# Will this change to a Trainium2 kernel pass its check?

The kernel runs 3 model parts in a row (dcn, ernie, nllbd) on the 8 cores of one Trainium2 chip. It is written with Tile and Bass and kept as a source tree under src/, which a build step joins into one file. The check builds it, runs it in the instruction-level simulator with the race detector on, and compares the outputs with a reference. The source before the change passes.

## The change

~~~diff
--- a/src/common/consts.py
+++ b/src/common/consts.py
@@ -36,12 +36,15 @@
         self.n_cols = col
     def buffers(self, first, last):
         return [(f"{self.layer}.vrows", (len(self.names), self.width), BF, first, last), (f"{self.layer}.vcols", (P, self.n_cols), F32, first, last)]
-    def load(self, st, engine):
+    def load(self, st, engine=None):
         rows = st.t[f"{self.layer}.vrows"] = st.arena.sb(f"{self.layer}.vrows")
         if len({m for *_, m in self.names}) > 1:
             st.nc.vector.memset(rows[:], 0.0)
-        for r, (name, first, m) in enumerate(self.names):
-            engine.dma_start(out=rows[r:r + 1, :m * P], in_=st.ins[name][first:first + m * P].unsqueeze(0))
+        dmas = [(rows[r:r + 1, :m * P], st.ins[name][first:first + m * P].unsqueeze(0)) for r, (name, first, m) in enumerate(self.names)]
+        if engine is None:
+            st.stream.small(rows, dmas)
+        for dst, src in dmas if engine else ():
+            engine.dma_start(out=dst, in_=src)
     def turn(self, st, banks, in_bf=None):
         rows, cols = st.t[f"{self.layer}.vrows"], st.arena.sb(f"{self.layer}.vcols")
         n_vec, r = len(self.names), 0
--- a/src/common/stream.py
+++ b/src/common/stream.py
@@ -39,6 +39,7 @@
     def __init__(self, st):
         self.st, self.t, self.waiting = st, BEGIN, []
         self.ring = [st.tc.alloc_semaphore(f"stream{i}") for i in range(RING)]
+        self.smalls, self.small_sem = [], st.tc.alloc_semaphore("stream_small")
     def add(self, stage, loads, slices=SPARING):
         for load in loads:
             if load.first == stage:
@@ -52,9 +53,16 @@
                 n *= d
             self.t = max(self.t, self.st.lanes.t) + n / BYTES_PER_NS
         self.st.lanes.events[f"w:{name}"] = self.t
+    def small(self, tile, dmas):
+        self.smalls.append((tile, dmas))
     def run(self, window=RING):
         nc, done, i = self.st.nc, {}, 0
         with self.st.tc.tile_critical(name="stream", done=done):
+            n_small = sum(len(dmas) for _, dmas in self.smalls)
+            for tile, dmas in self.smalls:
+                for dst, src in dmas:
+                    nc.sync.dma_start(out=dst, in_=src).then_inc(self.small_sem, DMA_INC)
+                done.setdefault((self.small_sem, DMA_INC * n_small), []).append(tile)
             for tile, dmas in self.waiting:
                 reached = {}
                 for dst, src in dmas:
@@ -66,5 +74,5 @@
                     i += 1
                 for lane, value in reached.items():
                     done.setdefault((self.ring[lane], value), []).append(tile)
-        self.waiting = []
+        self.waiting, self.smalls = [], []
 
--- a/src/ernie/tables.py
+++ b/src/ernie/tables.py
@@ -5,15 +5,14 @@
 from src.ernie.config import SCALE, VECTORS
 def start(st):
     nc, csn = st.nc, st.arena.sb("ernie.csn")
-    for i, name in enumerate(("ernie_cos", "ernie_sin")):
-        quarters = st.ins[name].rearrange("(jj jp q) e -> jp q jj e", jp=2, q=QUARTER)
-        for jp in (0, 1):
-            nc.sync.dma_start(out=csn[jp * BLOCK:(jp + 1) * BLOCK, i, :, :], in_=quarters[jp][bass.ds(st.pair * BLOCK, BLOCK), :, :])
+    quarters = [st.ins[name].rearrange("(jj jp q) e -> jp q jj e", jp=2, q=QUARTER) for name in ("ernie_cos", "ernie_sin")]
+    st.stream.small(csn, [(csn[jp * BLOCK:(jp + 1) * BLOCK, i, :, :], quarters[i][jp][bass.ds(st.pair * BLOCK, BLOCK), :, :])
+                          for i in (0, 1) for jp in (0, 1)])
     rows = np.arange(3 * P).reshape(3, P).T % BLOCK
     table = np.stack([rows + r // 2 * BLOCK for r in range(CORES)]).astype(np.float32)
     last_key = nc.inline_tensor(table.reshape(CORES * P, 3), name="ernie_last_key")
     thr = st.arena.sb("ernie.thr")
-    nc.sync.dma_start(out=thr[:], in_=last_key[bass.ds(st.pid * P, P), :])
+    st.stream.small(thr, [(thr[:], last_key[bass.ds(st.pid * P, P), :])])
     key = st.t["ernie.key"] = st.arena.sb("ernie.key")
     nc.gpsimd.iota(key[:], pattern=[[BLOCK, QUARTERS], [1, BLOCK]], base=0, channel_multiplier=0, allow_small_or_imprecise_dtypes=True)
     st.t["ernie.csn"], st.t["ernie.thr"] = csn, thr
--- a/src/nllbd/ffn.py
+++ b/src/nllbd/ffn.py
@@ -6,8 +6,7 @@
 def start(st):
     rows = st.arena.sb("nllbd.brow")
     first = st.pid // HT * HALF + st.pid % HT
-    for i, w in enumerate(ROWS):
-        st.nc.sync.dma_start(out=rows[:, i:i + 1], in_=st.ins[f"nllbd_b_{w}"][bass.ds(first, P, step=HT)].unsqueeze(1))
+    st.stream.small(rows, [(rows[:, i:i + 1], st.ins[f"nllbd_b_{w}"][bass.ds(first, P, step=HT)].unsqueeze(1)) for i, w in enumerate(ROWS)])
     st.t["nllbd.brow"] = rows
 def project(st, wide, small, i, which, xs, event):
     nc, w = st.nc, st.t[f"nllbd_w_{which}"]
--- a/src/schedule.py
+++ b/src/schedule.py
@@ -53,10 +53,10 @@
     st.stream.add("start", dcn.LOADS)
     st.stream.run()
     tables.start(st)
-    ERNIE_VECTORS.load(st, st.nc.sync)
+    ERNIE_VECTORS.load(st)
     st.stream.add("start", ernie.LOADS[:3])
     st.stream.run()
-    NLLBD_VECTORS.load(st, st.nc.sync)
+    NLLBD_VECTORS.load(st)
     ffn.start(st)
     memory.start(st)
     st.stream.add("start", nllbd.LOADS)
~~~

## Review

The diff adds a method small and a semaphore stream_small to src/common/stream.py, with one count for many tiles. This look, from that hunk, asks how run issues transfers, what the critical section and its done map contain, and what the ring semaphores count.

~~~text
$ cat -n src/common/stream.py | sed -n '1,75p'
1	from dataclasses import dataclass
2	from concourse import bass, mybir
3	from src.common.config import BF, P
4	BYTES_PER_NS = 180.0
5	BEGIN = 4000.0
6	RING = 6
7	SPARING = (slice(0, 108), slice(108, P))
8	DMA_INC = 16
9	@dataclass(frozen=True)
10	class Load:
11	    name: str
12	    k_tiles: int
13	    cols: int
14	    first: str
15	    last: str
16	    halves: str = "own"
17	    tiled: bool = False
18	    @property
19	    def buffer(self):
20	        return (self.name, (P, self.k_tiles, self.cols), BF, self.first, self.last)
21	    def dmas(self, st, tile, slices):
22	        src, out = st.ins[self.name], []
23	        n_half = 2 if self.halves else 1
24	        kt = self.k_tiles // n_half
25	        for h in range(n_half):
26	            rows = src[h * kt * P:(h + 1) * kt * P, :]
27	            if self.halves == "own":
28	                c = st.side if h == 0 else 1 - st.side
29	                rows = src[bass.ds(c * (kt * P), kt * P), :]
30	            to = tile[:, h * kt:(h + 1) * kt, :]
31	            if self.tiled:
32	                rows = rows.rearrange("(k p) c -> p k c", p=P)
33	                out += [(to[s, k, :], rows[s, k, :]) for k in range(kt) for s in slices]
34	            else:
35	                rows = rows.rearrange("(p k) c -> p k c", p=P)
36	                out += [(to[s, :, :], rows[s, :, :]) for s in slices]
37	        return out
38	class Stream:
39	    def __init__(self, st):
40	        self.st, self.t, self.waiting = st, BEGIN, []
41	        self.ring = [st.tc.alloc_semaphore(f"stream{i}") for i in range(RING)]
42	    def add(self, stage, loads, slices=SPARING):
43	        for load in loads:
44	            if load.first == stage:
45	                tile = self.st.t[load.name] = self.st.arena.sb(load.name)
46	                self.take(load.name, tile, load.dmas(self.st, tile, slices))
47	    def take(self, name, tile, dmas):
48	        self.waiting.append((tile, dmas))
49	        for dst, _ in dmas:
50	            n = mybir.dt.size(dst.dtype)
51	            for d in dst.shape:
52	                n *= d
53	            self.t = max(self.t, self.st.lanes.t) + n / BYTES_PER_NS
54	        self.st.lanes.events[f"w:{name}"] = self.t
55	    def run(self, window=RING):
56	        nc, done, i = self.st.nc, {}, 0
57	        with self.st.tc.tile_critical(name="stream", done=done):
58	            for tile, dmas in self.waiting:
59	                reached = {}
60	                for dst, src in dmas:
61	                    sem, turn = self.ring[i % window], i // window
62	                    if turn:
63	                        nc.sync.wait_ge(sem, DMA_INC * turn)
64	                    nc.sync.dma_start(out=dst, in_=src).then_inc(sem, DMA_INC)
65	                    reached[i % window] = DMA_INC * (turn + 1)
66	                    i += 1
67	                for lane, value in reached.items():
68	                    done.setdefault((self.ring[lane], value), []).append(tile)
69	        self.waiting = []
~~~

Lines 56 to 68 restart i at 0 in each run while reusing the ring semaphores, so counts depend on what the critical section does between runs. Following the hunk in src/schedule.py: how many runs exist, and which loads stand before each one?

~~~text
$ cat -n src/schedule.py | sed -n '1,80p'
1	from src.common import consts, exchange, rsqrt
2	from src.common.arena import Arena, Banks
3	from src.common.config import BF, D, QUARTERS
4	from src.common.consts import Consts, warm_up
5	from src.common.lanes import Lanes
6	from src.common.stream import Stream
7	from src.common.timed import Timed
8	from src.dcn import cross, deep, load, norm
9	from src.dcn import out as dcn_out
10	from src.dcn import plan as dcn
11	from src.dcn.config import VECTORS as DCN_VECTORS
12	from src.ernie import attention, enter, mlp, oproj, qkv, tables
13	from src.ernie import out as ernie_out
14	from src.ernie import plan as ernie
15	from src.ernie.config import VECTORS as ERNIE_VECTORS
16	from src.nllbd import attention as nllbd_attention
17	from src.nllbd import ffn, fold, memory
18	from src.nllbd import plan as nllbd
19	from src.nllbd.config import VECTORS as NLLBD_VECTORS
20	ORDER = ["first", "start", dcn.STAGE, "qkv", "attn", "end", "last"]
21	LOADS = [*dcn.LOADS, *ernie.LOADS, *nllbd.LOADS]
22	SHARED = [*dcn.SHARED, *ernie.SHARED, *nllbd.SHARED]
23	BUFFERS = [*consts.BUFFERS, *rsqrt.BUFFERS, *dcn.BUFFERS, *ernie.BUFFERS, *nllbd.BUFFERS, *SHARED, *(load.buffer for load in LOADS)]
24	SLOTS = dcn.SLOTS + ernie.SLOTS + nllbd.SLOTS
25	def run(st):
26	    tc, nc = st.tc, st.nc
27	    st.pid = nc.partition_id()
28	    st.pair, st.side = st.pid // 2, st.pid % 2
29	    st.lanes = Lanes()
30	    st.nc = nc = Timed(nc, st.lanes)
31	    st.lanes.patience = dict.fromkeys(("x1p", "x2p", "h1p0", "h1p4", "h2p", "kv"), 2500)
32	    y0 = nc.dram_tensor("y0_staged", [1024, D], BF)[:, :]
33	    y1 = nc.dram_tensor("y1_staged", [768, D], BF)[:, :]
34	    with tc.sbuf_pool(name="arena", bufs=1) as sbuf, tc.psum_pool(name="banks", bufs=1) as psum, tc.manual_schedule():
35	        st.arena = Arena(tc, sbuf, psum, BUFFERS, ORDER)
36	        st.stream = Stream(st)
37	        st.consts = Consts(st)
38	        load.start(st)
39	        loads(st)
40	        shared = []
41	        for name, *_ in SHARED:
42	            st.t[name] = st.arena.sb(name)
43	            shared.append(st.t[name])
44	        nllbd.reuse(st)
45	        with exchange.open_exchange(tc, [*shared, y0, y1], SLOTS, st.lanes) as ex:
46	            st.ex = ex
47	            first(st)
48	            lanes(st, y0, y1)
49	            st.lanes.run()
50	            print("LANES", int(st.lanes.t), sorted((int(v), k) for k, v in st.lanes.events.items()))
51	def loads(st):
52	    DCN_VECTORS.load(st, st.nc.gpsimd)
53	    st.stream.add("start", dcn.LOADS)
54	    st.stream.run()
55	    tables.start(st)
56	    ERNIE_VECTORS.load(st, st.nc.sync)
57	    st.stream.add("start", ernie.LOADS[:3])
58	    st.stream.run()
59	    NLLBD_VECTORS.load(st, st.nc.sync)
60	    ffn.start(st)
61	    memory.start(st)
62	    st.stream.add("start", nllbd.LOADS)
63	    st.stream.add("start", ernie.LOADS[3:])
64	    st.stream.run()
65	def first(st):
66	    warm_up(st, 7, 36)
67	    rsqrt.constants(st)
68	    nllbd_attention.start(st)
69	    load.turn(st, Banks(st.arena, (0, 1)))
70	    st.lanes.t = st.lanes.tau = 12000
71	def lanes(st, y0, y1):
72	    bank = lambda *b: Banks(st.arena, b)
73	    st.lanes.add(1, cross.lane(st, bank(0, 1), bank(6, 7)))
74	    st.lanes.add(2, norm.lane(st, bank(6, 7)))
75	    st.lanes.add(3, deep.lane(st, bank(2, 3, 4, 5)))
76	    st.lanes.add(5, tables.lane(st, bank(6, 7)))
77	    st.lanes.add(0, later_loads(st))
78	    st.lanes.add(1, ernie_lane(st, bank))
79	    st.lanes.add(0, nllbd_lane(st, bank))
80	    st.lanes.add(3, dcn_out.lane(st, bank(7), y0))
~~~

schedule.py lines 54, 58 and 64 give three runs in loads, and small queues feed the second and third. From line 57 of stream.py: where is tile_critical implemented, and where are done and manual_schedule handled in the libraries?

~~~text
$ grep -rnE 'tile_critical|manual_schedule|done\b.*=|alloc_semaphore' lib/concourse
(library or docs, not printed)
~~~

The grep is about the library side of the critical section. From the consts.py hunk: which engine writes the rows tile before the transfers, what reads it in turn, and which region does each transfer fill?

~~~text
$ cat -n src/common/consts.py | sed -n '1,75p'
1	from concourse.masks import make_identity
2	from src.common.config import ACT, BF, F32, P, tile_cols
3	BUFFERS = [
4	    ("k.ident", (P, P), BF, "first", "last"),
5	    ("k.identf", (P, P), F32, "first", "last"),
6	    ("k.onesf", (P, P), F32, "first", "last"),
7	    ("k.mean_half", (P, P), BF, "first", "last"),
8	    ("k.mean_full", (P, P), BF, "first", "last"),
9	    ("k.mean_col", (P, 1), BF, "first", "last"),
10	]
11	class Consts:
12	    def __init__(self, st):
13	        nc, sb = st.nc, st.arena.sb
14	        self.mean_half = sb("k.mean_half")
15	        nc.vector.memset(self.mean_half[:], 1.0 / 512)
16	        self.ident = sb("k.ident")
17	        make_identity(nc, self.ident[:])
18	        self.mean_full = sb("k.mean_full")
19	        nc.vector.memset(self.mean_full[:], 1.0 / 1024)
20	        self.identf, self.onesf, self.mean_col = sb("k.identf"), sb("k.onesf"), sb("k.mean_col")
21	        nc.gpsimd.tensor_copy(out=self.identf[:], in_=self.ident[:])
22	        nc.vector.memset(self.onesf[:], 1.0)
23	        nc.vector.memset(self.mean_col[:], 1.0 / 512)
24	def warm_up(st, bank, n):
25	    st.nc.scalar.activation(out=st.consts.onesf[:1, :1], in_=st.consts.onesf[:1, :1], func=ACT.Exp, scale=0.0)
26	    ps = st.arena.ps(bank, [P, P], F32, "warm")
27	    for i in range(n):
28	        st.nc.tensor.matmul(ps[:], lhsT=st.consts.mean_half[:], rhs=st.consts.mean_half[:], start=True, stop=True)
29	class Vectors:
30	    def __init__(self, layer, names):
31	        self.layer, self.names, self.at, col = layer, names, {}, 0
32	        self.width = max(m for *_, m in names) * P
33	        for name, first, m in names:
34	            self.at[name, first] = (col, m)
35	            col += m
36	        self.n_cols = col
37	    def buffers(self, first, last):
38	        return [(f"{self.layer}.vrows", (len(self.names), self.width), BF, first, last), (f"{self.layer}.vcols", (P, self.n_cols), F32, first, last)]
39	    def load(self, st, engine):
40	        rows = st.t[f"{self.layer}.vrows"] = st.arena.sb(f"{self.layer}.vrows")
41	        if len({m for *_, m in self.names}) > 1:
42	            st.nc.vector.memset(rows[:], 0.0)
43	        for r, (name, first, m) in enumerate(self.names):
44	            engine.dma_start(out=rows[r:r + 1, :m * P], in_=st.ins[name][first:first + m * P].unsqueeze(0))
45	    def turn(self, st, banks, in_bf=None):
46	        rows, cols = st.t[f"{self.layer}.vrows"], st.arena.sb(f"{self.layer}.vcols")
47	        n_vec, r = len(self.names), 0
48	        if in_bf:
49	            st.t[in_bf] = st.arena.sb(in_bf)
50	        for m in dict.fromkeys(m for *_, m in self.names):
51	            n = sum(x[2] == m for x in self.names)
52	            ps = banks.take([P, m, n_vec + n_vec % 2], BF, "vec")
53	            for i in range(m):
54	                st.turn(ps[:, i, :n_vec], rows[:, tile_cols(i, m)])
55	            c0 = self.at[self.names[r][:2]][0]
56	            for out in [cols] + ([st.t[in_bf]] if in_bf else []):
57	                st.nc.vector.tensor_copy(out=out[:, c0:c0 + n * m].rearrange("p (v i) -> p i v", i=m), in_=ps[:, :, r:r + n])
58	            r += n
59	        st.t[f"{self.layer}.vcols"] = cols
60	    def cols(self, st, name, first=0):
61	        c, m = self.at[name, first]
62	        return st.t[f"{self.layer}.vcols"][:, c:c + m]
63	    def col(self, st, name, i=0, first=0):
64	        return self.cols(st, name, first)[:, i:i + 1]
~~~

The grep pointed to tile_rust.pyi lines 849 to 854 for tile_critical with done. In consts.py, lines 41 to 44 memset rows on vector before the transfers when widths differ. What does the stub say of counts, several tiles under one key, reuse of a semaphore in a later section, and waits on entry?

~~~text
$ cat -n lib/concourse/tile_rust.pyi | sed -n '846,925p'
(library or docs, not printed)
~~~

The stub lines 849 to 855 give only the signature and do not answer on counts, reuse or entry waits. Do the docs describe done, its values, and a semaphore shared by sections?

~~~text
$ grep -rnE 'done=|`done`|tile_critical.*(semaphore|clear|wait)|(semaphore|sem).*tile_critical' docs
(library or docs, not printed)
~~~

The docs grep answered: 02-tile.md lines 135 to 160 cover done, its values counted from section entry, and sections that share a semaphore. What exactly is allowed for values, partial counts, memory dependencies at entry, and increments that overlap between sections?

~~~text
$ cat -n docs/trainium-docs/programming-models/02-tile.md | sed -n '116,170p'
(library or docs, not printed)
~~~

02-tile.md lines 147 to 161 answered: values count from section entry, sections may share a semaphore, and the body must add its largest listed value. One open hazard is a reader traced before the section that now writes it. Who names brow, vrows, csn, thr, stream.run, take or memory.start?

~~~text
$ grep -rnE 'brow|vrows|ernie\.csn|"ernie\.thr|stream\.(run|take|add|small)|VECTORS\.(turn|load|buffers)|alloc_semaphore|def start|VECTORS = ' src
src/ernie/config.py:11:VECTORS = Vectors("ernie", [("ernie_g_a", 0, HT), ("ernie_g_m", 0, HT)])
src/ernie/tables.py:6:def start(st):
src/ernie/tables.py:7:    nc, csn = st.nc, st.arena.sb("ernie.csn")
src/ernie/tables.py:15:    thr = st.arena.sb("ernie.thr")
src/ernie/tables.py:19:    st.t["ernie.csn"], st.t["ernie.thr"] = csn, thr
src/ernie/tables.py:21:    sb, csn, vec = st.arena.sb, st.t["ernie.csn"], st.nc.vector
src/ernie/tables.py:22:    csx, mask, key, thr = sb("ernie.csx"), sb("ernie.mask"), st.t["ernie.key"], st.t["ernie.thr"]
src/ernie/tables.py:48:    VECTORS.turn(st, banks)
src/ernie/plan.py:39:    ("ernie.csn", (2 * BLOCK, 2, 2, 64), BF, "start", "dcn"),
src/ernie/plan.py:43:    ("ernie.thr", (P, 3), F32, "start", "dcn"),
src/ernie/plan.py:58:] + VECTORS.buffers("start", "end")
src/ernie/oproj.py:6:def start(st):
src/nllbd/config.py:11:VECTORS = Vectors("nllbd", [(f"nllbd_{v}_{n}", h * HALF, HT) for n in "acm" for v in "gb" for h in (0, 1)] + [("nllbd_b_up", 0, UP)]
src/nllbd/plan.py:39:    ("nllbd.brow", (P, len(ROWS)), BF, "start", "end"),
src/nllbd/plan.py:44:] + VECTORS.buffers("start", "end")
src/nllbd/memory.py:8:    st.stream.take(f"nllbd.memn{m}", rows, [(rows[s, :], src[s, :]) for s in SPARING])
src/nllbd/memory.py:9:def start(st):
src/nllbd/memory.py:17:    VECTORS.turn(st, banks, "nllbd.bf")
src/nllbd/memory.py:19:    nc.vector.tensor_copy(out=st.t["nllbd.bown"][:], in_=st.t["nllbd.brow"][:])
src/nllbd/memory.py:26:            st.stream.run()
src/nllbd/attention.py:7:def start(st):
src/nllbd/ffn.py:6:def start(st):
src/nllbd/ffn.py:7:    rows = st.arena.sb("nllbd.brow")
src/nllbd/ffn.py:11:    st.t["nllbd.brow"] = rows
src/schedule.py:52:    DCN_VECTORS.load(st, st.nc.gpsimd)
src/schedule.py:53:    st.stream.add("start", dcn.LOADS)
src/schedule.py:54:    st.stream.run()
src/schedule.py:56:    ERNIE_VECTORS.load(st, st.nc.sync)
src/schedule.py:57:    st.stream.add("start", ernie.LOADS[:3])
src/schedule.py:58:    st.stream.run()
src/schedule.py:59:    NLLBD_VECTORS.load(st, st.nc.sync)
src/schedule.py:62:    st.stream.add("start", nllbd.LOADS)
src/schedule.py:63:    st.stream.add("start", ernie.LOADS[3:])
src/schedule.py:64:    st.stream.run()
src/schedule.py:111:    st.stream.add("qkv", ernie.LOADS)
src/schedule.py:112:    st.stream.add("qkv", nllbd.LOADS)
src/schedule.py:113:    st.stream.run()
src/schedule.py:115:    st.stream.add("end", nllbd.LOADS)
src/schedule.py:116:    st.stream.run()
src/dcn/cross.py:16:            VECTORS.turn(st, side)
(47 lines in all)
~~~

The grep answered: the nllbd vrows and brow are read in src/nllbd/memory.py lines 17 and 19, and line 26 holds another stream.run. From that file: does memory.start read brow or vrows, and in which position does it call take?

~~~text
$ cat -n src/nllbd/memory.py | sed -n '1,60p'
1	from src.common.config import ACT, BF, F32, HALF, HT, P, tile_cols
2	from src.common.linear import linear
3	from src.common.stream import SPARING
4	from src.nllbd.config import E, FT, MEM, VECTORS
5	def take(st, m):
6	    rows = st.t[f"nllbd.memn{m}"] = st.arena.sb(f"nllbd.memn{m % 2}")
7	    src = st.ins["nllbd_mem"][m * P:(m + 1) * P, :]
8	    st.stream.take(f"nllbd.memn{m}", rows, [(rows[s, :], src[s, :]) for s in SPARING])
9	def start(st):
10	    ck = st.t["nllbd.ck"] = st.arena.sb("nllbd.ck")
11	    st.nc.gpsimd.memset(ck[:], 0.0)
12	    take(st, 0)
13	    take(st, 1)
14	def lane(st, banks):
15	    nc, sb = st.nc, st.arena.sb
16	    yield "shared"
17	    VECTORS.turn(st, banks, "nllbd.bf")
18	    st.t["nllbd.bown"] = sb("nllbd.bown")
19	    nc.vector.tensor_copy(out=st.t["nllbd.bown"][:], in_=st.t["nllbd.brow"][:])
20	    yield None
21	    st.lanes.signal("vectors")
22	    memt, ck, cv = sb("nllbd.memt"), st.t["nllbd.ck"], sb("nllbd.cv")
23	    for m in range(MEM // P):
24	        if m == 2:
25	            take(st, m)
26	            st.stream.run()
27	        yield f"w:nllbd.memn{m}"
28	        ps = banks.take([P, FT, P], BF, "mem")
29	        for k in range(FT):
30	            st.turn(ps[:, k, :], st.t[f"nllbd.memn{m}"][:, tile_cols(k % HT, HT, k // HT * HALF)])
31	        nc.scalar.copy(out=memt[:, :, m * P:(m + 1) * P], in_=ps[:])
32	        yield None
33	    yield "w:nllbd_w_cv"
34	    wk, wv = st.t["nllbd_w_ck"], st.t["nllbd_w_cv"]
35	    def keys(n0, ps):
36	        for hd in range(2):
37	            rows = slice(hd * E, (hd + 1) * E)
38	            nc.scalar.activation(out=ck[rows, hd, :], in_=ps[rows, 0, :], func=ACT.Identity, bias=VECTORS.col(st, "nllbd_b_ck")[rows, :], scale=1.0)
39	    yield from linear(st, banks, 1, range(FT), lambda k, n: wk[:, k, :], lambda k: memt[:, k, :], MEM, keys, name="ck")
40	    ps = banks.take([P, MEM // P, P], F32, "cv")
41	    for m in range(MEM // P):
42	        for k in range(FT):
43	            st.mm(ps[:, m, :], memt[:, k, m * P:(m + 1) * P], wv[:, k, :], m == 0 and k == 0, k == FT - 1)
44	    nc.vector.tensor_copy(out=cv[:], in_=ps[:])
45	    st.t["nllbd.cv"] = cv
46	    st.lanes.signal("mem")
~~~

memory.py lines 9 to 13 only memset ck and take two tiles, and lines 17 and 19 read vrows and brow in a lane, after loads. Open: how tiles share bytes. From schedule.py line 2 and each sb call: how does Arena place csn, thr, vrows and brow, and does it use pool tiles or names shared by placement?

~~~text
$ cat -n src/common/arena.py | sed -n '1,75p'
1	import math
2	from concourse import mybir
3	BANKS, BANK_BYTES = 8, 2048
4	SBUF_BYTES = 212_480
5	ALIGN = 64
6	def size_of(shape, dtype):
7	    return -(-math.prod(shape[1:]) * mybir.dt.size(dtype) // ALIGN) * ALIGN
8	def pack(buffers, order):
9	    at = {stage: i for i, stage in enumerate(order)}
10	    spans = [(at[first], at[last], size_of(shape, dtype), name) for name, shape, dtype, first, last in buffers]
11	    placed, offsets = [], {}
12	    for a, b, size, name in sorted(spans, key=lambda s: (s[0] - s[1], -s[2])):
13	        place = 0
14	        for lo, hi in sorted((o, o + n) for x, y, n, o in placed if not (y < a or b < x)):
15	            if place + size <= lo:
16	                break
17	            place = max(place, hi)
18	        placed.append((a, b, size, place))
19	        offsets[name] = place
20	        assert place + size <= SBUF_BYTES, f"SBUF plan: {name} ends at {place + size}"
21	    return offsets
22	class Arena:
23	    def __init__(self, tc, sbuf, psum, buffers, order):
24	        self.tc, self.sbuf, self.psum = tc, sbuf, psum
25	        self.offsets = pack(buffers, order)
26	        self.shapes = {b[0]: (b[1], b[2]) for b in buffers}
27	        self.count = 0
28	    def sb(self, name):
29	        shape, dtype = self.shapes[name]
30	        tag = name.replace(".", "_")
31	        return self.sbuf.tile(list(shape), dtype, name=tag, tag=tag, offset=self.offsets[name])
32	    def ps(self, bank, shape, dtype, name="ps"):
33	        assert math.prod(shape[1:]) * mybir.dt.size(dtype) <= (BANKS - bank) * BANK_BYTES
34	        self.count += 1
35	        tag = f"{name}_{self.count}"
36	        return self.psum.tile(list(shape), dtype, name=tag, tag=tag, offset=bank * BANK_BYTES)
37	class Banks:
38	    def __init__(self, arena, banks):
39	        self.arena, self.banks, self.at = arena, list(banks), 0
40	    def take(self, shape, dtype, name="acc"):
41	        bank = self.banks[self.at % len(self.banks)]
42	        self.at += 1
43	        return self.arena.ps(bank, shape, dtype, name)
~~~

arena.py lines 28 to 31 answered: sb asks the pool for a tile at a packed offset, and the change edits neither BUFFERS nor stages. Open: the semaphore ceiling and several transfers in flight on one semaphore. Do the docs limit the value, the outstanding transfers, or the increment of a transfer?

~~~text
$ grep -rnE '(semaphore|increment).*(maximum|overflow|32767|65535|at most|saturat)|(outstanding|in flight).*(DMA|dma_start|semaphore)|then_inc.*(16|multiple)|DMA.*(each|adds|increments?).* 16\b' docs/trainium-docs
(library or docs, not printed)
~~~

The docs grep answered in part: 05-dma-engines.md line 152 says that when two transfers in flight share a semaphore, a wait for a count below their total can pass before the earlier one has fully landed; the one ceiling its lines show on a total is GpSimd's 65,535. From the grep on csn and thr: where does src/ernie/tables.py read them, and does start touch them before the section?

~~~text
$ cat -n src/ernie/tables.py | sed -n '1,56p'
1	import numpy as np
2	from concourse import bass
3	from src.common.config import ALU, BF, BLOCK, CORES, P, QUARTER, QUARTERS
4	from src.common.softmax import BIG
5	from src.ernie.config import SCALE, VECTORS
6	def start(st):
7	    nc, csn = st.nc, st.arena.sb("ernie.csn")
8	    for i, name in enumerate(("ernie_cos", "ernie_sin")):
9	        quarters = st.ins[name].rearrange("(jj jp q) e -> jp q jj e", jp=2, q=QUARTER)
10	        for jp in (0, 1):
11	            nc.sync.dma_start(out=csn[jp * BLOCK:(jp + 1) * BLOCK, i, :, :], in_=quarters[jp][bass.ds(st.pair * BLOCK, BLOCK), :, :])
12	    rows = np.arange(3 * P).reshape(3, P).T % BLOCK
13	    table = np.stack([rows + r // 2 * BLOCK for r in range(CORES)]).astype(np.float32)
14	    last_key = nc.inline_tensor(table.reshape(CORES * P, 3), name="ernie_last_key")
15	    thr = st.arena.sb("ernie.thr")
16	    nc.sync.dma_start(out=thr[:], in_=last_key[bass.ds(st.pid * P, P), :])
17	    key = st.t["ernie.key"] = st.arena.sb("ernie.key")
18	    nc.gpsimd.iota(key[:], pattern=[[BLOCK, QUARTERS], [1, BLOCK]], base=0, channel_multiplier=0, allow_small_or_imprecise_dtypes=True)
19	    st.t["ernie.csn"], st.t["ernie.thr"] = csn, thr
20	def prepare(st):
21	    sb, csn, vec = st.arena.sb, st.t["ernie.csn"], st.nc.vector
22	    csx, mask, key, thr = sb("ernie.csx"), sb("ernie.mask"), st.t["ernie.key"], st.t["ernie.thr"]
23	    swap = st.t["ernie.swap"] = sb("ernie.swap")
24	    by_pair = lambda x: x[:].rearrange("p (f two) -> p f two", two=2)
25	    for a, b in ((0, 1), (1, 0)):
26	        vec.tensor_copy(out=by_pair(swap)[:, :, a], in_=by_pair(st.consts.ident)[:, :, b])
27	    pairs = csx[:].rearrange("t i j (f two) -> t i j f two", two=2)
28	    vec.tensor_copy(out=pairs[:, :, :, :, 1], in_=csn[:])
29	    vec.tensor_copy(out=pairs[:, 0, :, :, 0], in_=csn[:, 0, :, :])
30	    vec.tensor_scalar(out=pairs[:, 1, :, :, 0], in0=csn[:, 1, :, :], scalar1=-1.0, scalar2=None, op0=ALU.mult)
31	    for rt in range(3):
32	        vec.tensor_scalar(out=mask[:, rt, :, :], in0=key[:], scalar1=thr[:, rt:rt + 1], scalar2=BIG, op0=ALU.is_gt, op1=ALU.mult)
33	    st.t["ernie.csx"], st.t["ernie.mask"] = csx, mask
34	def lane(st, banks):
35	    yield "x3"
36	    prepare(st)
37	    yield None
38	    nc, csx, cs, n = st.nc, st.t["ernie.csx"], st.arena.sb("ernie.cs"), 2 * BLOCK
39	    ps = banks.take([P, 2, 2, n], BF, "tables")
40	    for i in (0, 1):
41	        for jj in (0, 1):
42	            st.turn(ps[:, i, jj, :], csx[:, i, jj, :])
43	    flat = ps[:].rearrange("p i j t -> p i (j t)")
44	    nc.vector.tensor_copy(out=cs[:, 0:2, :], in_=flat)
45	    nc.vector.tensor_scalar(out=cs[:, 2:4, :], in0=flat, scalar1=SCALE, scalar2=None, op0=ALU.mult)
46	    st.t["ernie.cs"] = cs
47	    yield 0
48	    VECTORS.turn(st, banks)
~~~

tables.py lines 6 to 19 answered: start does not read csn or thr; lines 28 to 32 read both on vector, reached from the lane. Readers follow the sections in traced order. Still open by reading: the total number of semaphores and the way Timed passes transfers. Question for the check: does the changed kernel pass?

## Verdict

1. The change moves the small loads of csn, thr, the ernie and nllbd vrows, and brow from ordinary Tile transfers into the stream sections of schedule.py lines 58 and 64, on one semaphore, stream_small.
2. Early count, the main risk: several transfers in flight share a semaphore, and a wait for part of their total can pass before the transfer it is meant for has fully landed (05-dma-engines.md line 152). The change lists each small tile at 16 times n_small, the total of its section, so a partial count releases nothing. Runs without smalls list no key.
3. Reuse in the next run: with done=, values count from section entry, and Tile holds back a section's increments of a listed semaphore, other than those from other cores, until the count of the section before it is complete (02-tile.md lines 147, 157 and 174).
4. Overwrite by the memset: consts.py line 42 clears vrows on vector when widths differ. With done=, Tile holds an instruction of the body back until the work that precedes it on each tensor it accesses is done (02-tile.md line 153). The small loads write separate rows or columns.
5. Readers: tables.py lines 28 to 32 and 48 and memory.py lines 17 and 19 run in lanes, traced after loads (schedule.py lines 39 and 48). memory.start reads neither vrows nor brow.
6. Memory: arena.py lines 28 to 31 make pool tiles; the change alters no buffer or stage.
7. Blocking: smalls precede the ring transfers on sync and wait on earlier work, so a cycle is unlikely; the code ahead in load.start was not read. Semaphore supply and Timed were not read and remain open, weighed as small. The outcome is likely a pass.

Forecast: passes.

## The check

~~~text
tile_stack_dcn_ernie_nllbd.py: 38 modules, 1638 lines
Relative error of output 0 in the simulator: 4.344e-03
Relative error of output 1 in the simulator: 5.619e-03
Relative error of output 2 in the simulator: 7.119e-03
1 passed
~~~

## What the pass rests on

The check passed, which answers the question of the last note. The trace weighed the full total as the main guard, since transfers in flight share stream_small. Question: if each small tile is listed at the running count instead, with the final value still the full total, does the detector object?

Every small tile is listed in done at the total of all small transfers of its section. No transfer in that section waits for another small one, so increments of later transfers can stand in for those of an earlier one. With a running count, a reader of csn, listed at 16 times 4, could pass on increments of the thr or vrows transfers while csn has not fully landed. The last tile still gets the full total, so the build should accept it. The run should fail with a semaphore race.

~~~diff
--- a/src/common/stream.py
+++ b/src/common/stream.py
@@ -58,8 +58,9 @@
     def run(self, window=RING):
         nc, done, i = self.st.nc, {}, 0
         with self.st.tc.tile_critical(name="stream", done=done):
-            n_small = sum(len(dmas) for _, dmas in self.smalls)
+            n_small = 0
             for tile, dmas in self.smalls:
+                n_small += len(dmas)
                 for dst, src in dmas:
                     nc.sync.dma_start(out=dst, in_=src).then_inc(self.small_sem, DMA_INC)
                 done.setdefault((self.small_sem, DMA_INC * n_small), []).append(tile)
~~~

The build accepts the kernel, and the simulator stops with a SemaphoreRace that names stream_small, at a wait for a partial count that increments of different sync transfers can meet.

~~~text
tile_stack_dcn_ernie_nllbd.py: 38 modules, 1639 lines
E   concourse.bass_interp.WorkerRaceCondition: Worker process crashed during simulation: 1 (exit code 1), 2 (exit code 1)
E   Worker 1 raised bass_rust.SemaphoreRace: DVE (I-1680) waits for semaphore $107 stream_small >= 64, which can be met by SP (I-226) (incremented it to 16), SP (I-227) (incremented it to 32), SP (I-228) (incremented it to 48), SP (I-229) (incremented it to 64) and also by SP (I-226) (incremented it to 16), SP (I-227) (incremented it to 32), SP (I-228) (incremented it to 48), SP (I-229) (incremented it to 64), SP (I-230) (incremented it to 80), SP (I-231) (incremented it to 96), SP (I-232) (incremented it to 112), SP (I-302) (incremented it to 464): on hardware the wait may pass after either.
E   (The other workers' errors are in this exception's `raised`, and on stderr.)
1 failed
~~~

## Why

In the changed src/common/stream.py, small transfers share stream_small with no wait between them in the body, and each small tile is listed in done at its section's total; that version passed. With only the listed value changed to a running count, the run ended in a SemaphoreRace: DVE waited for stream_small >= 64, the value listed for csn, which SP I-226 to I-229 could meet, and also a set that adds I-230, I-231, I-232 and I-302. No run isolates the order between the two sections that use stream_small, or the order after the vrows memset. In these runs, counts held where the body waited before it reused a ring semaphore, as in the source before the change too, or where stream_small was listed at the section total, and a running count without such waits failed.

Read before the verdict: src/common/stream.py:1-75, src/schedule.py:1-80, src/common/consts.py:1-75, lib/concourse/tile_rust.pyi:846-925, docs/trainium-docs/programming-models/02-tile.md:116-170, src/nllbd/memory.py:1-60, src/common/arena.py:1-75, src/ernie/tables.py:1-56.
